# Will this change to a Trainium2 kernel pass its check?

The kernel runs 3 model parts in a row (bertb, ebf, cerebras) on the 8 cores of one Trainium2 chip. It is written with Tile and Bass and kept as a source tree under src/, which a build step joins into one file. The check builds it, runs it in the instruction-level simulator with the race detector on, and compares the outputs with a reference. The source before the change passes.

## The change

~~~diff
--- a/src/bertb/attention.py
+++ b/src/bertb/attention.py
@@ -1,6 +1,6 @@
 from src.bertb import qkv
 from src.bertb.config import HEADS, PARTS, T
-from src.common.attention import Group, Pipeline, Unit
+from src.common.attention_twice import Group, TwoPass
 from src.common.types import P
 def run(ctx):
     nc, mem = ctx.nc, ctx.mem
@@ -10,10 +10,9 @@
         mix = mem[f"b.mix{part}"]
         nc.gpsimd.memset(mix[64:, :, 1, :], 0.0)
         for head in range(HEADS):
-            units = [Unit(qT[:, head, start + i * P : start + (i + 1) * P], kT[:, head // 2, :]) for i in range(tiles)]
             base = head % 2 * 64
             out = mix[base : base + 64, :, head // 2, :].rearrange("p c (i u) -> p c i u", i=tiles)
-            groups.append(Group(units, [v[:, t, head, :] for t in range(T // P)], out, "(i c u) -> c i u", mix[:]))
-    pipe = Pipeline(ctx, "b", groups, qkv.values(ctx), P, T, ((0, 3), (3, 3)), 5, lambda u, c: ("dve", "act")[c])
-    pipe.run([qT[:], kT[:], v[:], ctx.consts.ident[:]])
+            values = [v[:, t, head, :] for t in range(T // P)]
+            groups.append(Group(qT[:, head, start : start + tiles * P], kT[:, head, :], 64 - base, values, out, "(i c u) -> c i u", mix[:]))
+    TwoPass(ctx, "b", groups, qkv.values(ctx), T).run([kT[:], v[:], ctx.consts.ident[:]], qT[:])
 
--- a/src/bertb/loads.py
+++ b/src/bertb/loads.py
@@ -11,13 +11,16 @@
             stream.load(tile, [(tile[:], part_rows(ctx, part).rearrange("(u h i) d -> h u i d", h=2, i=m)[h])])
             if h == 0 and part == "B":
                 weight(ctx, "b.wk", "bertb_w_k")
+                _columns(ctx)
+    for n in "qv":
+        weight(ctx, f"b.w{n}", f"bertb_w_{n}")
+    stream.load(mem["b.bv"], [repeated(mem["b.bv"], ins["bertb_b_v"])])
+def _columns(ctx):
+    ins = ctx.ins
     cols = ctx.share["b.cols"] = Columns(ctx, "b", {
         "q0": column(ins["bertb_b_q"][:P]), "q1": column(ins["bertb_b_q"][P:]),
         "k0": column(ins["bertb_b_k"][:P]), "k1": column(ins["bertb_b_k"][P:]), "up": spread(ins["bertb_b_up"])})
-    cols.load(ctx)
-    for n in "qv":
-        weight(ctx, f"b.w{n}", f"bertb_w_{n}")
-    stream.load(mem["b.bv"], [repeated(mem["b.bv"], ins["bertb_b_v"])])
+    ctx.stream.load(cols.raw, list(cols.loads()))
 def part_rows(ctx, part):
     x = ctx.ins["bertb_x"]
     return x[:A_TOKENS, :] if part == "A" else x[A_TOKENS:, :]
--- a/src/bertb/plan.py
+++ b/src/bertb/plan.py
@@ -11,12 +11,12 @@
         Buf("b.raw", (32,), "b.in", "b.qkv"),
         Buf("b.cols", (32,), "b.in", "b.up", F32),
         Buf("b.rows", (2, D), "b.in", "b.down", parts=1),
-        Buf("b.kT", (2, T), "b.qkv", "b.att"),
+        Buf("b.kT", (HEADS, T), "b.qkv", "b.att"),
         Buf("b.qT", (HEADS, T // 2), "b.qkv", "b.att"),
         Buf("b.v", (T // 128, HEADS, 128), "b.qkv", "b.att"),
-        *(Buf(f"b.p{i}", (T,), "b.att", "b.att") for i in range(4)),
         *(Buf(f"b.pT{i}", (T // 128, 384), "b.att", "b.att") for i in range(2)),
-        Buf("b.peak", (4,), "b.att", "b.att", F32),
+        Buf("b.part", (2, 3, 3), "b.att", "b.att", F32),
+        Buf("b.top", (2, 3), "b.att", "b.att"),
         *(Buf(f"b.{n}", (384,), "b.att", "b.att", F32, parts=64) for n in ("log", "inv")),
         Buf("b.wo", (8, D), "b.in", "b.mix"),
         Buf("b.wup", (KT, FF), "b.in", "b.up"),
--- a/src/bertb/qkv.py
+++ b/src/bertb/qkv.py
@@ -1,5 +1,5 @@
 import concourse.bass as bass
-from src.bertb.config import GROUP, KT, T
+from src.bertb.config import GROUP, HEADS, KT, T
 from src.common import evac
 from src.common.arena import Ring
 from src.common.attention import Values
@@ -10,9 +10,13 @@
 COLUMNS = ((0, "B", 0), (0, "A", 384), (1, "B", 640), (1, "A", 1024))
 HALF = T // 2
 def prepare(ctx):
-    ctx.nc.gpsimd.memset(ctx.mem["b.qT"][:], 0.0)
-    ctx.nc.gpsimd.memset(ctx.mem["b.kT"][64:, 1, :], 0.0)
-    ctx.nc.gpsimd.memset(ctx.mem["b.v"][:, :, :, 64:], 1.0)
+    nc, mem = ctx.nc, ctx.mem
+    nc.gpsimd.memset(mem["b.kT"][:], 0.0)
+    for head in range(HEADS):
+        row = 64 - head % 2 * 64
+        nc.gpsimd.memset(mem["b.kT"][row : row + 1, head, :], 1.0)
+    nc.gpsimd.memset(mem["b.qT"][:], 0.0)
+    nc.gpsimd.memset(mem["b.v"][:, :, :, 64:], 1.0)
 def run(ctx):
     mem, cols = ctx.mem, ctx.share["b.cols"]
     turns, acc = Ring(mem, (4, 5, 6, 7)), Ring(mem, (0, 1, 2, 3))
@@ -26,7 +30,9 @@
         n = tiles * P
         for slot, parts in ((0, P), (1, 64)):
             ps = _project(ctx, acc, "k", slot, parts, xT[:, :, start : start + n])
-            evac.add_bias(ctx.nc, "act", mem["b.kT"][:parts, slot, start : start + n], ps, cols.col(f"k{slot}", 0, parts))
+            for base in range(0, parts, 64):
+                out = mem["b.kT"][base : base + 64, 2 * slot + base // 64, start : start + n]
+                evac.add_bias(ctx.nc, "act", out, ps[base : base + 64], cols.col(f"k{slot}", 0, 64, base))
     own = HALF * (ctx.pid % 2)
     for start, n in ((384, 256), (0, 384)):
         for slot, parts in ((0, P), (1, 64)):
--- a/src/common/attention.py
+++ b/src/common/attention.py
@@ -1,7 +1,7 @@
 from dataclasses import dataclass
 from src.common import evac, softmax
 from src.common.matmul import accumulate, chunks
-from src.common.types import AF, ALU, BF16, P
+from src.common.types import BF16, P
 ENGINES = ("dve", "act")
 @dataclass
 class Unit:
@@ -167,10 +167,7 @@
     def _queue(self, engine):
         return self.nc.vector if engine == "dve" else self.nc.scalar
     def _value_copy(self, i):
-        out = self.values.out[i]
-        in_ = self._value_bank(i).rearrange("p t (h e) -> p t h e", h=out.shape[2])
-        self.nc.vector.wait_ge(self.sem["V"], i + 1)
-        self.nc.vector.tensor_tensor(out=out, in0=in_, in1=self.values.bias, op=ALU.add).then_inc(self.sem["B"], 1)
+        softmax.biased_values(self.nc, self.sem, i, self.values, self._value_bank(i))
     def _peak(self, u):
         nc, i = self.nc, u % 4
         nc.vector.wait_ge(self.sem["S"], u + 1)
@@ -195,19 +192,7 @@
             out = self.pT[g % 2][:, a : a + m, i * self.n : (i + 1) * self.n]
             evac.copy(self.nc, engine, out, self.t[:, :m, :]).then_inc(self.sem[engine], 1)
     def _invert(self, g):
-        nc, sem, width = self.nc, self.sem, len(self.groups[g].units) * self.n
-        nc.scalar.wait_ge(sem["A"], g + 1)
-        nc.scalar.activation(self.log[:64, :width], self.acc[64:, :width], AF.Ln).then_inc(sem["L"], 1)
-        nc.scalar.wait_ge(sem["L"], 2 * g + 1)
-        if g:
-            nc.scalar.wait_ge(sem["N"], g)
-        nc.scalar.activation(self.inv[:64, :width], self.log[:64, :width], AF.Exp, scale=-1.0).then_inc(sem["L"], 1)
+        softmax.invert_sums(self.nc, self.sem, g, self.acc, self.log, self.inv, len(self.groups[g].units) * self.n)
     def _normalize(self, g):
-        nc, group = self.nc, self.groups[g]
-        width = len(group.units) * self.n
-        nc.vector.wait_ge(self.sem["L"], 2 * g + 2)
-        left, right = group.order.split("->")
-        sizes = dict(zip(right.split(), group.out.shape[1:]))
-        in0, in1 = (ap[:64, :width].rearrange(f"p {left}-> p {right}", **sizes) for ap in (self.acc, self.inv))
-        nc.vector.tensor_tensor(out=group.out, in0=in0, in1=in1, op=ALU.mult).then_inc(self.sem["N"], 1)
+        softmax.scale_rows(self.nc, self.sem, g, self.groups[g], self.acc, self.inv, len(self.groups[g].units) * self.n)
 
--- /dev/null
+++ b/src/common/attention_twice.py
@@ -0,0 +1,182 @@
+from dataclasses import dataclass
+from src.common import softmax
+from src.common.matmul import accumulate, chunks
+from src.common.types import AF, ALU, AX, P
+@dataclass
+class Group:
+    q: object
+    k: object
+    row: int
+    v: list
+    out: object
+    order: str
+    tile: object
+    @property
+    def width(self):
+        return self.q.shape[1]
+    @property
+    def units(self):
+        return self.width // P
+class TwoPass:
+    RING = 3
+    SLOTS = ((3, 4), (5, 6))
+    def __init__(self, ctx, name, groups, values, keys):
+        self.ctx, self.nc, self.groups, self.values, self.keys = ctx, ctx.nc, groups, values, keys
+        mem, self.tiles = ctx.mem, keys // P
+        self.ring = [mem.bank(b, (P, 512)) for b in range(self.RING)]
+        self.slots = [mem.bank(a, (P, 1024)) for a, _ in self.SLOTS]
+        self.acc = mem.bank(7, (P, 512))
+        self.pT = [mem[f"{name}.pT{i}"] for i in range(2)]
+        self.part, self.top, self.log, self.inv = (mem[f"{name}.{n}"] for n in ("part", "top", "log", "inv"))
+        self.sem = {k: ctx.tc.alloc_semaphore(f"{name}_{k}") for k in "SMCXEALNVB"}
+        self.pieces = chunks(keys, 512)
+        self.entries = [e for g, x in enumerate(groups) for e in (*(("max", g, u, c) for u in range(x.units) for c in range(len(self.pieces))), ("row", g))]
+        self.entry = {e: n for n, e in enumerate(self.entries)}
+        self.steps = [(g, a, n) for g, x in enumerate(groups) for a, n in chunks(self.tiles, 1024 // (512 if x.width > 256 else 256))]
+        self.step = {(g, a): i for i, (g, a, _) in enumerate(self.steps)}
+    def run(self, reads, rows):
+        sem, groups = self.sem, len(self.groups)
+        done = {
+            (sem["S"], len(self.entries)): [*reads, self.top[:]], (sem["M"], len(self.entries)): [*(t[:] for t in self.ring), self.part[:]],
+            (sem["C"], groups): [], (sem["X"], len(self.steps)): [*reads, rows], (sem["E"], len(self.steps)): [t[:] for t in self.slots],
+            (sem["A"], groups): [*reads, *(t[:] for t in self.pT)], (sem["L"], 2 * groups): [self.log[:]],
+            (sem["N"], groups): [self.acc[:], self.inv[:]], (sem["V"], len(self.values.out)): self.values.reads,
+            (sem["B"], len(self.values.out)): self.values.reads}
+        for g, group in enumerate(self.groups):
+            done.setdefault((sem["N"], g + 1), []).append(group.tile)
+        with self.ctx.tc.tile_critical(name="attention_twice", done=done):
+            self._pe()
+            self._dve()
+            self._act()
+    def _first(self, g):
+        return [e for e in self.entries if e[1] == g and e[0] == "max"] if g < len(self.groups) else []
+    def _pe(self):
+        values = list(range(len(self.values.out)))
+        for n, e in enumerate(self._first(0)):
+            self._scores(e)
+            if n >= self.RING - 1 and values:
+                self._value(values.pop(0))
+        for i in values:
+            self._value(i)
+        self._row(0)
+        for g in range(len(self.groups)):
+            steps = [s for s in self.steps if s[0] == g]
+            ahead = self._first(g + 1)
+            share = -(-len(ahead) // max(1, len(steps) - 1))
+            for i, (_, a, n) in enumerate(steps):
+                self._second(g, a, n)
+                for e in ahead[i * share : (i + 1) * share]:
+                    self._scores(e)
+                if i:
+                    self._product(*steps[i - 1])
+            if g + 1 < len(self.groups):
+                self._row(g + 1)
+            self._product(*steps[-1])
+    def _dve(self):
+        values = list(range(len(self.values.out)))
+        for n, e in enumerate(self._first(0)):
+            self._peak(e)
+            if n >= self.RING - 1 and values:
+                self._value_copy(values.pop(0))
+        self._combine(0)
+        for i in values:
+            self._value_copy(i)
+        self._row_copy(0)
+        for g in range(len(self.groups)):
+            for e in self._first(g + 1):
+                self._peak(e)
+            if g + 1 < len(self.groups):
+                self._combine(g + 1)
+            if g:
+                self._normalize(g - 1)
+            if g + 1 < len(self.groups):
+                self._row_copy(g + 1)
+        self._normalize(len(self.groups) - 1)
+    def _act(self):
+        for g in range(len(self.groups)):
+            for i, s in enumerate([s for s in self.steps if s[0] == g]):
+                self._exp(*s)
+                if i == 0 and g:
+                    self._invert(g - 1)
+        self._invert(len(self.groups) - 1)
+    def _free(self, n):
+        if n >= self.RING:
+            self.nc.tensor.wait_ge(self.sem["M"], n - self.RING + 1)
+        return self.ring[n % self.RING]
+    def _scores(self, e):
+        _, g, u, c = e
+        n, (a, size), group = self.entry[e], self.pieces[c], self.groups[g]
+        out = self._free(n)[:, :size]
+        self.nc.tensor.matmul(out, lhsT=group.q[:, u * P : (u + 1) * P], rhs=group.k[:, a : a + size], start=True, stop=True).then_inc(self.sem["S"], 1)
+    def _peak(self, e):
+        _, g, u, c = e
+        n, size = self.entry[e], self.pieces[c][1]
+        self.nc.vector.wait_ge(self.sem["S"], n + 1)
+        out = self.part[:, g % 2, u, c : c + 1]
+        softmax.negative_peak(self.nc, out, self.ring[n % self.RING][:, :size]).then_inc(self.sem["M"], 1)
+    def _combine(self, g):
+        nc, units = self.nc, self.groups[g].units
+        nc.vector.wait_ge(self.sem["M"], self.entry["row", g])
+        nc.vector.tensor_reduce(out=self.top[:, g % 2, :units], in_=self.part[:, g % 2, :units, :], axis=AX.X, op=ALU.min).then_inc(self.sem["C"], 1)
+    def _row(self, g):
+        nc, group, n = self.nc, self.groups[g], self.entry["row", g]
+        out = self._free(n)
+        nc.tensor.wait_ge(self.sem["C"], g + 1)
+        for u in range(group.units):
+            mine = out[group.row : group.row + 1, u * P : (u + 1) * P]
+            last = nc.tensor.matmul(mine, lhsT=self.top[:, g % 2, u : u + 1], rhs=self.ctx.consts.ident[:], start=True, stop=True)
+        last.then_inc(self.sem["S"], 1)
+    def _row_copy(self, g):
+        nc, group, n = self.nc, self.groups[g], self.entry["row", g]
+        nc.vector.wait_ge(self.sem["S"], n + 1)
+        row = slice(group.row, group.row + 1)
+        nc.vector.tensor_copy(out=group.q[row, :], in_=self.ring[n % self.RING][row, : group.width]).then_inc(self.sem["M"], 1)
+    def _slot(self, g, a, n):
+        width = self.groups[g].width
+        part = 512 if width > 256 else 256
+        return self.slots[self.step[g, a] % 2][:, : n * part].rearrange("p (t w) -> p t w", w=part)[:, :, :width]
+    def _second(self, g, a, n):
+        nc, group, i = self.nc, self.groups[g], self.step[g, a]
+        if a == 0:
+            nc.tensor.wait_ge(self.sem["M"], self.entry["row", g] + 1)
+        if i >= 2:
+            nc.tensor.wait_ge(self.sem["E"], i - 1)
+        elif i == 0:
+            nc.tensor.wait_ge(self.sem["B"], len(self.values.out))
+        out = self._slot(g, a, n)
+        for t in range(n):
+            last = nc.tensor.matmul(out[:, t, :], lhsT=group.k[:, (a + t) * P : (a + t + 1) * P], rhs=group.q, start=True, stop=True)
+        last.then_inc(self.sem["X"], 1)
+    def _exp(self, g, a, n):
+        nc, i = self.nc, self.step[g, a]
+        nc.scalar.wait_ge(self.sem["X"], i + 1)
+        if a == 0 and g > 1:
+            nc.scalar.wait_ge(self.sem["A"], g - 1)
+        out = self.pT[g % 2][:, a : a + n, : self.groups[g].width]
+        nc.scalar.activation(out, self._slot(g, a, n), AF.Exp).then_inc(self.sem["E"], 1)
+    def _product(self, g, a, n):
+        nc, group = self.nc, self.groups[g]
+        nc.tensor.wait_ge(self.sem["E"], self.step[g, a] + 1)
+        if a == 0 and g:
+            nc.tensor.wait_ge(self.sem["N"], g)
+        for t in range(a, a + n):
+            last = nc.tensor.matmul(self.acc[:, : group.width], lhsT=group.v[t], rhs=self.pT[g % 2][:, t, : group.width], start=t == 0, stop=t == self.tiles - 1)
+        if a + n == self.tiles:
+            last.then_inc(self.sem["A"], 1)
+    def _invert(self, g):
+        softmax.invert_sums(self.nc, self.sem, g, self.acc, self.log, self.inv, self.groups[g].width)
+    def _normalize(self, g):
+        softmax.scale_rows(self.nc, self.sem, g, self.groups[g], self.acc, self.inv, self.groups[g].width)
+    def _value_bank(self, i):
+        _, tiles, heads, e = self.values.out[i].shape
+        bank = self.slots[i // 2 % 2][:, i % 2 * 512 : i % 2 * 512 + tiles * heads * e]
+        return bank.rearrange("p (t f) -> p t f", t=tiles)
+    def _value(self, i):
+        if i >= 4:
+            self.nc.tensor.wait_ge(self.sem["B"], i - 3)
+        for j, terms in enumerate(self.values.terms[i]):
+            last = accumulate(self.nc, self._value_bank(i)[:, j, :], terms)
+        last.then_inc(self.sem["V"], 1)
+    def _value_copy(self, i):
+        softmax.biased_values(self.nc, self.sem, i, self.values, self._value_bank(i))
+
--- a/src/common/params.py
+++ b/src/common/params.py
@@ -7,11 +7,14 @@
             self.at[key] = self.n
             self.n += v.shape[1] if len(v.shape) == 2 else v.shape[1] * v.shape[2]
         ctx.nc.gpsimd.memset(self.raw[:], 0.0)
-    def load(self, ctx):
+    def loads(self):
         for key, v in self.vectors.items():
             a, n = self.at[key], v.shape[1] if len(v.shape) == 2 else v.shape[1] * v.shape[2]
             out = self.raw[: v.shape[0], a : a + n]
-            ctx.nc.gpsimd.dma_start(out=out if len(v.shape) == 2 else out.rearrange("p (j m) -> p j m", m=v.shape[2]), in_=v)
+            yield (out if len(v.shape) == 2 else out.rearrange("p (j m) -> p j m", m=v.shape[2])), v
+    def load(self, ctx):
+        for out, in_ in self.loads():
+            ctx.nc.gpsimd.dma_start(out=out, in_=in_)
     def convert(self, ctx):
         ctx.nc.gpsimd.tensor_copy(out=self.cols[:, : self.n], in_=self.raw[:, : self.n])
     def col(self, key, m=0, parts=P, base=0):
--- a/src/common/softmax.py
+++ b/src/common/softmax.py
@@ -10,4 +10,22 @@
     return nc.vector.tensor_reduce(out=peak, in_=s, axis=AX.X, op=ALU.max, negate=True)
 def exp_rows(nc, p, s, peak, total=None):
     return nc.scalar.activation(p, s, AF.Exp, bias=peak, scale=1.0, accum_out=total)
+def biased_values(nc, sem, i, values, bank):
+    out = values.out[i]
+    nc.vector.wait_ge(sem["V"], i + 1)
+    in_ = bank.rearrange("p t (h e) -> p t h e", h=out.shape[2])
+    nc.vector.tensor_tensor(out=out, in0=in_, in1=values.bias, op=ALU.add).then_inc(sem["B"], 1)
+def invert_sums(nc, sem, g, acc, log, inv, width):
+    nc.scalar.wait_ge(sem["A"], g + 1)
+    nc.scalar.activation(log[:64, :width], acc[64:, :width], AF.Ln).then_inc(sem["L"], 1)
+    nc.scalar.wait_ge(sem["L"], 2 * g + 1)
+    if g:
+        nc.scalar.wait_ge(sem["N"], g)
+    nc.scalar.activation(inv[:64, :width], log[:64, :width], AF.Exp, scale=-1.0).then_inc(sem["L"], 1)
+def scale_rows(nc, sem, g, group, acc, inv, width):
+    nc.vector.wait_ge(sem["L"], 2 * g + 2)
+    left, right = group.order.split("->")
+    sizes = dict(zip(right.split(), group.out.shape[1:]))
+    in0, in1 = (ap[:64, :width].rearrange(f"p {left}-> p {right}", **sizes) for ap in (acc, inv))
+    nc.vector.tensor_tensor(out=group.out, in0=in0, in1=in1, op=ALU.mult).then_inc(sem["N"], 1)
 
~~~

## Review

No result has been printed yet; the diff replaces Pipeline with TwoPass in src/bertb/attention.py and changes the kT layout. How does the present Pipeline place its banks, semaphores and critical section, and which instructions does it order for PE, vector and scalar?

~~~text
$ cat -n src/common/attention.py | sed -n '1,80p'
1	from dataclasses import dataclass
2	from src.common import evac, softmax
3	from src.common.matmul import accumulate, chunks
4	from src.common.types import AF, ALU, BF16, P
5	ENGINES = ("dve", "act")
6	@dataclass
7	class Unit:
8	    q: object
9	    k: object
10	    extra: tuple = None
11	@dataclass
12	class Group:
13	    units: list
14	    v: list
15	    out: object
16	    order: str
17	    tile: object
18	@dataclass
19	class Values:
20	    terms: list
21	    out: list
22	    bias: object
23	    reads: list
24	class Pipeline:
25	    def __init__(self, ctx, name, groups, values, n, keys, slots, step, copier):
26	        self.ctx, self.nc, self.name, self.groups, self.values = ctx, ctx.nc, name, groups, values
27	        self.n, self.keys, self.copier = n, keys, copier
28	        self.units = [u for g in groups for u in g.units]
29	        self.starts = [sum(len(x.units) for x in groups[:g]) for g in range(len(groups) + 1)]
30	        self.pieces = chunks(keys // P, step)
31	        mem = ctx.mem
32	        self.s = [mem.bank(b, (n, width * 512)) for b, width in slots]
33	        self.turned, self.acc = mem.bank(6, (P, 512)), mem.bank(7, (P, 512))
34	        self.t = self.turned[:].bitcast(BF16)[:, : step * n].rearrange("p (j n) -> p j n", n=n)
35	        self.p = [mem[f"{name}.p{i}"] for i in range(4)]
36	        self.pT = [mem[f"{name}.pT{i}"] for i in range(2)]
37	        self.peak, self.log, self.inv = mem[f"{name}.peak"], mem[f"{name}.log"], mem[f"{name}.inv"]
38	        kinds = ("S", "M", "E", "T", "A", "L", "N", "V", "B", *ENGINES)
39	        self.sem = {k: ctx.tc.alloc_semaphore(f"{name}_{k}") for k in kinds}
40	        self.plan = self._products()
41	        self.copied = {}
42	        count = dict.fromkeys(ENGINES, 0)
43	        for u in range(len(self.units)):
44	            for c in range(len(self.pieces)):
45	                e = self._copier(u, c)
46	                count[e] += 1
47	                self.copied[u, c] = (e, count[e])
48	        self.count = count
49	    def run(self, reads):
50	        units, groups, sem, fills = len(self.units), len(self.groups), self.sem, len(self.values.out)
51	        done = {
52	            (sem["S"], units): reads, (sem["M"], units): [], (sem["E"], units): [self.peak[:], *(t[:] for t in self.s)],
53	            (sem["T"], units * len(self.pieces)): [t[:] for t in self.p], (sem["A"], groups): [*reads, *(t[:] for t in self.pT)],
54	            (sem["L"], 2 * groups): [self.log[:]], (sem["N"], groups): [self.acc[:], self.inv[:]],
55	            (sem["V"], fills): self.values.reads, (sem["B"], fills): self.values.reads}
56	        for e in ENGINES:
57	            done[sem[e], self.count[e]] = [self.turned[:]]
58	        for g, group in enumerate(self.groups):
59	            done.setdefault((sem["N"], g + 1), []).append(group.tile)
60	        with self.ctx.tc.tile_critical(name=f"{self.name}_attention", done=done):
61	            self._pe()
62	            self._dve()
63	            self._act()
64	    def _pe(self):
65	        ahead, count, pairs = len(self.s), len(self.units), len(self.values.out)
66	        half = (pairs + 1) // 2
67	        for u in range(ahead):
68	            self._scores(u)
69	        for i in range(half):
70	            self._value(i)
71	        self._scores(ahead)
72	        for i in range(half, pairs):
73	            self._value(i)
74	        for u in range(count):
75	            for c in range(len(self.pieces)):
76	                self._transposes(u, c)
77	                if c == 0 and u + ahead + 1 < count:
78	                    self._scores(u + ahead + 1)
79	            for piece in self.plan.get(u, ()):
80	                self._product(*piece)
~~~

The lines show Pipeline's constructor, done map and engine order, with banks 6 and 7 for turned and acc; the rest of the engine order was not shown. The new class hands done entries to tile_critical. How does src/bertb/qkv.py fill kT, qT and v, and what are its value terms and banks?

~~~text
$ cat -n src/bertb/qkv.py | sed -n '1,75p'
1	import concourse.bass as bass
2	from src.bertb.config import GROUP, KT, T
3	from src.common import evac
4	from src.common.arena import Ring
5	from src.common.attention import Values
6	from src.common.matmul import accumulate
7	from src.common.transpose import to_features
8	from src.common.types import P
9	from src.common.views import broadcast
10	COLUMNS = ((0, "B", 0), (0, "A", 384), (1, "B", 640), (1, "A", 1024))
11	HALF = T // 2
12	def prepare(ctx):
13	    ctx.nc.gpsimd.memset(ctx.mem["b.qT"][:], 0.0)
14	    ctx.nc.gpsimd.memset(ctx.mem["b.kT"][64:, 1, :], 0.0)
15	    ctx.nc.gpsimd.memset(ctx.mem["b.v"][:, :, :, 64:], 1.0)
16	def run(ctx):
17	    mem, cols = ctx.mem, ctx.share["b.cols"]
18	    turns, acc = Ring(mem, (4, 5, 6, 7)), Ring(mem, (0, 1, 2, 3))
19	    xT, count = mem["b.xT"], 0
20	    for half, part, start in COLUMNS:
21	        tiles = GROUP[part] // 2
22	        for i in range(tiles):
23	            a = start + i * P
24	            to_features(ctx, turns, mem[f"b.x{part}{half}"][:, i, :], xT[:, :, a : a + P], ("dve", "act")[count % 2])
25	            count += 1
26	        n = tiles * P
27	        for slot, parts in ((0, P), (1, 64)):
28	            ps = _project(ctx, acc, "k", slot, parts, xT[:, :, start : start + n])
29	            evac.add_bias(ctx.nc, "act", mem["b.kT"][:parts, slot, start : start + n], ps, cols.col(f"k{slot}", 0, parts))
30	    own = HALF * (ctx.pid % 2)
31	    for start, n in ((384, 256), (0, 384)):
32	        for slot, parts in ((0, P), (1, 64)):
33	            ps = _project(ctx, acc, "q", slot, parts, xT[:, :, bass.ds(own + start, n)])
34	            for base in range(0, parts, 64):
35	                out = mem["b.qT"][base : base + 64, 2 * slot + base // 64, start : start + n]
36	                evac.add_bias(ctx.nc, "dve", out, ps[base : base + 64], cols.col(f"q{slot}", 0, 64, base), 0.125)
37	def _project(ctx, acc, name, slot, parts, x):
38	    w, n = ctx.mem[f"b.w{name}"], x.shape[2]
39	    ps = acc.next(P, 384)[:parts, :n]
40	    accumulate(ctx.nc, ps, ((w[:, k, slot * P : slot * P + parts], x[:, k, :]) for k in range(KT)))
41	    return ps
42	def values(ctx):
43	    mem = ctx.mem
44	    tile = lambda t: [(mem["b.xT"][:, k, t * P : (t + 1) * P], mem["b.wv"][:, k, :]) for k in range(KT)]
45	    v, bias = mem["b.v"], mem["b.bv"][:].rearrange("p (h e) -> p h e", e=64)
46	    pairs = range(0, T // P, 2)
47	    out = [v[:, t : t + 2, :, :64] for t in pairs]
48	    return Values([[tile(t), tile(t + 1)] for t in pairs], out, broadcast(bias, 1, 2), [mem["b.xT"][:], mem["b.wv"][:], mem["b.bv"][:]])
~~~

The lines show five value pairs if T is 1280, and xT and kT written before attention. Hazards now open: PE product waiting on N while vector peaks wait on S; larger kT in SBUF; ring and slot banks; column loads on the stream; rows written into qT. What group order and widths does src/bertb/attention.py set?

~~~text
$ cat -n src/bertb/attention.py | sed -n '1,25p'
1	from src.bertb import qkv
2	from src.bertb.config import HEADS, PARTS, T
3	from src.common.attention import Group, Pipeline, Unit
4	from src.common.types import P
5	def run(ctx):
6	    nc, mem = ctx.nc, ctx.mem
7	    qT, kT, v = mem["b.qT"], mem["b.kT"], mem["b.v"]
8	    groups = []
9	    for part, start, tiles in PARTS:
10	        mix = mem[f"b.mix{part}"]
11	        nc.gpsimd.memset(mix[64:, :, 1, :], 0.0)
12	        for head in range(HEADS):
13	            units = [Unit(qT[:, head, start + i * P : start + (i + 1) * P], kT[:, head // 2, :]) for i in range(tiles)]
14	            base = head % 2 * 64
15	            out = mix[base : base + 64, :, head // 2, :].rearrange("p c (i u) -> p c i u", i=tiles)
16	            groups.append(Group(units, [v[:, t, head, :] for t in range(T // P)], out, "(i c u) -> c i u", mix[:]))
17	    pipe = Pipeline(ctx, "b", groups, qkv.values(ctx), P, T, ((0, 3), (3, 3)), 5, lambda u, c: ("dve", "act")[c])
18	    pipe.run([qT[:], kT[:], v[:], ctx.consts.ident[:]])
~~~

In the same step as the group order: the values of T, HEADS, PARTS and the body of chunks decide how many steps and score pieces each group has. Which lines of src/ define them, and does chunks split evenly or by full steps?

~~~text
$ grep -rnE '^(T|HEADS|PARTS|GROUP|KT|D|FF|A_TOKENS|P)\b.*=|def chunks|return \[\(.*(min|range)|yield .*min\(' src
src/ebf/config.py:1:T, D, FF, GATE, MUP = 768, 768, 3072, 1536, 1536
src/ebf/config.py:2:HEADS, HD = 3, 64
src/ebf/config.py:3:KT = D // 128
src/ebf/config.py:5:GROUP = 6
src/common/matmul.py:6:def chunks(n, step):
src/common/matmul.py:7:    return [(a, min(step, n - a)) for a in range(0, n, step)]
src/common/types.py:7:P = 128
src/cerebras/config.py:1:T, D, FF, HALF = 256, 1536, 6144, 768
src/cerebras/config.py:4:KT = D // 128
src/bertb/config.py:1:T, D, FF = 1280, 768, 3072
src/bertb/config.py:2:HEADS, HD = 3, 64
src/bertb/config.py:3:KT = D // 128
src/bertb/config.py:4:A_TOKENS, B_TOKENS = 512, 768
src/bertb/config.py:6:GROUP = {"A": 4, "B": 6}
src/bertb/config.py:7:PARTS = (("A", 384, 2), ("B", 0, 3))
~~~

PARTS puts three width-256 groups before three width-384 groups, and chunks takes full steps: 3 steps, then 5 steps per group. In group 3, PE would issue 6 of 9 scores ahead before its first product waits N >= 3. The build could still fail first: what lifetimes does src/bertb/plan.py give kT and its neighbours?

~~~text
$ cat -n src/bertb/plan.py | sed -n '1,50p'
1	from src.bertb.config import A, A_TOKENS, B, B_TOKENS, D, FF, GROUP, HEADS, KT, T
2	from src.common.arena import Buf
3	from src.common.types import F32
4	STAGES = ("b.in", "b.qkv", "b.att", "b.mix", "b.up", "b.down")
5	def buffers():
6	    out = [
7	        *(Buf(f"b.x{part}{half}", (m // 2, D), "b.in", "b.qkv") for half in range(2) for part, m in GROUP.items()),
8	        Buf("b.xT", (KT, T), "b.in", "b.att"),
9	        *(Buf(f"b.w{n}", (KT, HEADS * 64), "b.in", "b.att") for n in "qkv"),
10	        Buf("b.bv", (HEADS * 64,), "b.in", "b.att"),
11	        Buf("b.raw", (32,), "b.in", "b.qkv"),
12	        Buf("b.cols", (32,), "b.in", "b.up", F32),
13	        Buf("b.rows", (2, D), "b.in", "b.down", parts=1),
14	        Buf("b.kT", (2, T), "b.qkv", "b.att"),
15	        Buf("b.qT", (HEADS, T // 2), "b.qkv", "b.att"),
16	        Buf("b.v", (T // 128, HEADS, 128), "b.qkv", "b.att"),
17	        *(Buf(f"b.p{i}", (T,), "b.att", "b.att") for i in range(4)),
18	        *(Buf(f"b.pT{i}", (T // 128, 384), "b.att", "b.att") for i in range(2)),
19	        Buf("b.peak", (4,), "b.att", "b.att", F32),
20	        *(Buf(f"b.{n}", (384,), "b.att", "b.att", F32, parts=64) for n in ("log", "inv")),
21	        Buf("b.wo", (8, D), "b.in", "b.mix"),
22	        Buf("b.wup", (KT, FF), "b.in", "b.up"),
23	        Buf("b.wdown", (FF // 128, D), "b.in", "b.down"),
24	        Buf("b.hid", (FF // 128, A + B), "b.up", "b.down"),
25	        Buf("b.x1T", (KT, A + B), "b.mix", "b.up"),
26	        *(Buf(f"b.{n}", (D,), "b.in", "b.mix", parts=B) for n in ("ga", "ba")),
27	        *(Buf(f"b.{n}", (D,), "b.in", "b.down", parts=B) for n in ("gm", "bm")),
28	    ]
29	    for part, tokens, own in (("A", A_TOKENS, A), ("B", B_TOKENS, B)):
30	        out += [
31	            Buf(f"b.mix{part}", (8, 2, own // 2), "b.att", "b.mix"),
32	            Buf(f"b.got{part}", (2, 8, own // 2), "b.att", "b.mix"),
33	            Buf(f"b.own{part}", (D,), "b.in", "b.mix", parts=own),
34	            Buf(f"b.r{part}", (D,), "b.mix", "b.down", F32, parts=own),
35	            Buf(f"b.h{part}", (D,), "b.mix", "b.up", parts=own),
36	            Buf(f"b.y{part}", (D,), "b.down", "e.merge", parts=own),
37	            Buf(f"b.small{part}", (16,), "b.mix", "b.down", F32, parts=own),
38	        ]
39	    return out
~~~

Placement by src/common/arena.py, named in the imports of src/bertb/qkv.py, decides whether a larger b.kT fits. Where does src/ define the arena's limit, its placement of Buf and its phase order, the bank method and the critical section's done argument?

~~~text
$ grep -rnE 'class |def |tile_critical|LIMIT|SBUF|raise |assert |KB|\* 1024' src/common/arena.py
4:SBUF_BYTES = 212_800
9:class Buf:
17:    def nbytes(self):
22:def assign(bufs, stages):
25:    assert len(spans) == len(bufs) and all(a <= b for a, b in spans.values())
33:    raise AssertionError(f"arena: {worst.name} ({worst.nbytes} B) does not fit in {worst.first}..{worst.last}")
34:def _place(order, spans):
44:        if spot + b.nbytes > SBUF_BYTES:
49:class Arena:
50:    def __init__(self, tc, stack, bufs, stages):
56:    def __getitem__(self, name):
61:    def fresh(self, name):
64:    def bank(self, first, shape, dtype=F32):
67:class Ring:
68:    def __init__(self, arena, slots):
70:    def next(self, *shape, dtype=F32):
~~~

The two printed results give SBUF_BYTES 212_800 and lifetimes: b.kT grows by 2560 B over b.qkv to b.att while four b.p tiles of 2560 B leave b.att. How does src/common/arena.py choose offsets, and what would bank return for a 1024-column slot?

~~~text
$ cat -n src/common/arena.py | sed -n '1,76p'
1	from dataclasses import dataclass
2	from random import Random
3	from src.common.types import BF16, F32, P, size_of
4	SBUF_BYTES = 212_800
5	BANK_BYTES = 2048
6	TRIES = 400
7	BANKS = 8
8	@dataclass(frozen=True)
9	class Buf:
10	    name: str
11	    free: tuple
12	    first: str
13	    last: str
14	    dtype: object = BF16
15	    parts: int = P
16	    @property
17	    def nbytes(self):
18	        n = size_of(self.dtype)
19	        for f in self.free:
20	            n *= f
21	        return -(-n // 32) * 32
22	def assign(bufs, stages):
23	    at = {s: i for i, s in enumerate(stages)}
24	    spans = {b.name: (at[b.first], at[b.last]) for b in bufs}
25	    assert len(spans) == len(bufs) and all(a <= b for a, b in spans.values())
26	    order, dice, worst = sorted(bufs, key=lambda b: (-b.nbytes, b.name)), Random(1), None
27	    for _ in range(TRIES):
28	        offsets, worst = _place(order, spans)
29	        if worst is None:
30	            return offsets
31	        order.remove(worst)
32	        order.insert(dice.randrange(max(1, len(order) // 2)), worst)
33	    raise AssertionError(f"arena: {worst.name} ({worst.nbytes} B) does not fit in {worst.first}..{worst.last}")
34	def _place(order, spans):
35	    placed, offsets = [], {}
36	    for b in order:
37	        first, last = spans[b.name]
38	        spot = 0
39	        for low, high, a, z in sorted(placed):
40	            if a <= last and first <= z:
41	                if spot + b.nbytes <= low:
42	                    break
43	                spot = max(spot, high)
44	        if spot + b.nbytes > SBUF_BYTES:
45	            return None, b
46	        placed.append((spot, spot + b.nbytes, first, last))
47	        offsets[b.name] = spot
48	    return offsets, None
49	class Arena:
50	    def __init__(self, tc, stack, bufs, stages):
51	        self.offsets = assign(bufs, stages)
52	        self.bufs = {b.name: b for b in bufs}
53	        self.sbuf = stack.enter_context(tc.sbuf_pool(name="arena", bufs=1))
54	        self.psum = stack.enter_context(tc.psum_pool(name="banks", bufs=1))
55	        self.tiles, self.count = {}, 0
56	    def __getitem__(self, name):
57	        if name not in self.tiles:
58	            b = self.bufs[name]
59	            self.tiles[name] = self.sbuf.tile([b.parts, *b.free], b.dtype, name=name.replace(".", "_"), offset=self.offsets[name])
60	        return self.tiles[name]
61	    def fresh(self, name):
62	        self.tiles.pop(name, None)
63	        return self[name]
64	    def bank(self, first, shape, dtype=F32):
65	        self.count += 1
66	        return self.psum.tile(list(shape), dtype, name=f"bank{first}_{self.count}", offset=first * BANK_BYTES)
67	class Ring:
68	    def __init__(self, arena, slots):
69	        self.arena, self.slots, self.turn = arena, list(slots), 0
70	    def next(self, *shape, dtype=F32):
71	        slot = self.slots[self.turn % len(self.slots)]
72	        self.turn += 1
73	        return self.arena.fresh(slot) if isinstance(slot, str) else self.arena.bank(slot, shape, dtype)
~~~

In the same step as the arena lines: other tensors may live across the b stages and leave less room. Which Buf lines, stage tuples and widths in src/ name a b stage, and which code assigns the stage order of the whole kernel?

~~~text
$ grep -rnE '"b\.(in|qkv|att|mix|up|down)"|STAGES|^A, B|^(A|B) =' src
src/ebf/plan.py:4:STAGES = ("e.x", "e.in", "e.qkv", "e.att", "e.conv", "e.mix", "e.merge", "e.up", "e.down")
src/ebf/plan.py:8:        Buf("e.raw", (112,), "b.in", "b.mix"),
src/ebf/plan.py:9:        Buf("e.cols", (112,), "b.in", "e.down", F32),
src/ebf/plan.py:10:        Buf("t.raw", (120,), "b.in", "b.mix"),
src/ebf/plan.py:11:        Buf("t.cols", (120,), "b.in", "b.up", F32),
src/ebf/plan.py:12:        Buf("e.diag", ((TAPS + MERGE_TAPS) * m, 128), "b.up", "e.merge"),
src/ebf/plan.py:13:        Buf("e.flip", (TILE,), "b.in", "e.att"),
src/ebf/plan.py:14:        Buf("e.mask", (WIN + 8 * OWN,), "b.in", "e.merge"),
src/ebf/plan.py:15:        Buf("e.bias", (HEADS, TILES, T), "b.mix", "e.att", parts=TILE),
src/ebf/plan.py:16:        *(Buf(f"e.w{n}", (KT, HEADS * 64), "b.mix", "e.att") for n in "qkv"),
src/ebf/plan.py:17:        Buf("e.rows", (2, D), "b.in", "e.down", parts=1),
src/ebf/plan.py:18:        Buf("e.bv", (HEADS * 64,), "b.in", "e.att"),
src/ebf/plan.py:19:        Buf("e.win1", (KT, GATE), "b.att", "e.in"),
src/ebf/plan.py:20:        Buf("e.win0", (KT, GATE), "b.mix", "e.in"),
src/ebf/plan.py:22:        Buf("e.wout", (m, D), "b.down", "e.conv"),
src/ebf/plan.py:26:        Buf("e.xn", (D,), "b.down", "e.x", parts=OWN),
src/ebf/plan.py:27:        Buf("e.xnT", (KT, OWN), "b.down", "e.in"),
src/ebf/plan.py:28:        Buf("e.xh", (10, KT, OWN), "b.down", "e.in"),
src/ebf/plan.py:56:        Buf("e.small", (16,), "b.down", "e.down", F32, parts=OWN),
src/schedule.py:10:STAGES = (*b_plan.STAGES, *e_plan.STAGES, *c_plan.STAGES)
src/schedule.py:12:    return [*consts.buffers(STAGES[0], STAGES[-1]), *b_plan.buffers(), *e_plan.buffers(), *c_plan.buffers()]
src/schedule.py:15:        mem = Arena(tc, stack, buffers(), STAGES)
src/cerebras/plan.py:4:STAGES = ("c.x", "c.qkv", "c.att", "c.proj", "c.norm", "c.up", "c.down", "c.out")
src/cerebras/plan.py:11:        Buf("c.raw", (64,), "b.in", "b.mix"),
src/cerebras/plan.py:12:        Buf("c.cols", (64,), "b.in", "c.up", F32),
src/cerebras/plan.py:14:        Buf("c.rows", (2, COLS), "b.in", "c.out", parts=1),
src/bertb/config.py:5:A, B = 64, 96
src/bertb/plan.py:4:STAGES = ("b.in", "b.qkv", "b.att", "b.mix", "b.up", "b.down")
src/bertb/plan.py:7:        *(Buf(f"b.x{part}{half}", (m // 2, D), "b.in", "b.qkv") for half in range(2) for part, m in GROUP.items()),
src/bertb/plan.py:8:        Buf("b.xT", (KT, T), "b.in", "b.att"),
src/bertb/plan.py:9:        *(Buf(f"b.w{n}", (KT, HEADS * 64), "b.in", "b.att") for n in "qkv"),
src/bertb/plan.py:10:        Buf("b.bv", (HEADS * 64,), "b.in", "b.att"),
src/bertb/plan.py:11:        Buf("b.raw", (32,), "b.in", "b.qkv"),
src/bertb/plan.py:12:        Buf("b.cols", (32,), "b.in", "b.up", F32),
src/bertb/plan.py:13:        Buf("b.rows", (2, D), "b.in", "b.down", parts=1),
src/bertb/plan.py:14:        Buf("b.kT", (2, T), "b.qkv", "b.att"),
src/bertb/plan.py:15:        Buf("b.qT", (HEADS, T // 2), "b.qkv", "b.att"),
src/bertb/plan.py:16:        Buf("b.v", (T // 128, HEADS, 128), "b.qkv", "b.att"),
src/bertb/plan.py:17:        *(Buf(f"b.p{i}", (T,), "b.att", "b.att") for i in range(4)),
src/bertb/plan.py:18:        *(Buf(f"b.pT{i}", (T // 128, 384), "b.att", "b.att") for i in range(2)),
(56 lines in all)
~~~

Arena shares bytes by stage only, and the b.att set loses the 10240 B of the four b.p tiles while b.kT adds 2560 B, so the fit looks likely. The changed column load goes through stream.load, whose code has not been shown. Where do src/ lines define load on the stream and its order of waits, queue and tile?

~~~text
$ grep -rnE 'class Stream|def load|def weight|def _|dma_start|wait_ge|tile_critical|\.stream *=|Stream\(' src/common
src/common/params.py:3:    def __init__(self, ctx, prefix, vectors):
src/common/params.py:10:    def load(self, ctx):
src/common/params.py:14:            ctx.nc.gpsimd.dma_start(out=out if len(v.shape) == 2 else out.rearrange("p (j m) -> p j m", m=v.shape[2]), in_=v)
src/common/arena.py:34:def _place(order, spans):
src/common/arena.py:50:    def __init__(self, tc, stack, bufs, stages):
src/common/arena.py:56:    def __getitem__(self, name):
src/common/arena.py:68:    def __init__(self, arena, slots):
src/common/stream.py:3:class Stream:
src/common/stream.py:4:    def __init__(self, ctx):
src/common/stream.py:7:    def load(self, tile, pieces, after=None):
src/common/stream.py:11:        with tc.tile_critical(name=f"load{self.turn}", done={(sem, 16 * len(pieces)): [tile[:]]}):
src/common/stream.py:19:                queue.dma_start(out=out, in_=in_).then_inc(sem, 16)
src/common/consts.py:7:    def __init__(self, ctx):
src/common/attention.py:25:    def __init__(self, ctx, name, groups, values, n, keys, slots, step, copier):
src/common/attention.py:60:        with self.ctx.tc.tile_critical(name=f"{self.name}_attention", done=done):
src/common/attention.py:64:    def _pe(self):
src/common/attention.py:83:    def _dve(self):
src/common/attention.py:100:    def _act(self):
src/common/attention.py:111:    def _ended(self, step, count):
src/common/attention.py:114:    def _scores(self, u):
src/common/attention.py:117:            self.nc.tensor.wait_ge(self.sem["E"], u - ahead + 1)
src/common/attention.py:119:    def _value(self, i):
src/common/attention.py:121:            self.nc.tensor.wait_ge(self.sem["B"], i - 1)
src/common/attention.py:125:    def _value_bank(self, i):
src/common/attention.py:128:    def _transposes(self, u, c):
src/common/attention.py:133:            nc.tensor.wait_ge(self.sem[e], n)
src/common/attention.py:135:            nc.tensor.wait_ge(self.sem["B"], len(self.values.out))
src/common/attention.py:136:        nc.tensor.wait_ge(self.sem["E"], u + 1)
src/common/attention.py:141:    def _products(self):
src/common/attention.py:149:    def _product(self, g, first, count):
src/common/attention.py:156:                    nc.tensor.wait_ge(self.sem[e], n)
src/common/attention.py:158:                nc.tensor.wait_ge(self.sem["N"], g)
src/common/attention.py:160:                nc.tensor.wait_ge(self.sem["B"], len(self.values.out))
src/common/attention.py:165:    def _copier(self, u, c):
src/common/attention.py:167:    def _queue(self, engine):
src/common/attention.py:169:    def _value_copy(self, i):
src/common/attention.py:172:        self.nc.vector.wait_ge(self.sem["V"], i + 1)
src/common/attention.py:174:    def _peak(self, u):
src/common/attention.py:176:        nc.vector.wait_ge(self.sem["S"], u + 1)
src/common/attention.py:178:    def _exp(self, u):
(52 lines in all)
~~~

In the same step as the stream search: the rule by which a critical section with a done map is ordered and released was not in any printed line. Which lib files define tile_critical and its done argument, and where are they?

~~~text
$ grep -rnE 'def tile_critical|done\b.*(:|=)' lib/concourse
(library or docs, not printed)
~~~

The src search placed Stream.load at src/common/stream.py lines 7 to 19, and the lib search pointed to lib/concourse/tile_rust.pyi at line 849 for tile_critical. What does its done argument demand of the semaphores and tiles, and could the build refuse the new map?

~~~text
$ cat -n lib/concourse/tile_rust.pyi | sed -n '849,925p'
(library or docs, not printed)
~~~

In the same step as the tile_critical text: the column loads now go through Stream.load, with five vectors in one call. How many increments does src/common/stream.py expect per load, and which queues and waits does it use?

~~~text
$ cat -n src/common/stream.py | sed -n '1,30p'
1	from src.common.order import depend
2	RING = 12
3	class Stream:
4	    def __init__(self, ctx):
5	        self.ctx, self.turn, self.last = ctx, 0, None
6	        self.sems = [ctx.tc.alloc_semaphore(f"stream{i}") for i in range(RING)]
7	    def load(self, tile, pieces, after=None):
8	        tc, queue = self.ctx.tc, self.ctx.nc.sync
9	        sem = self.sems[self.turn % RING]
10	        self.turn += 1
11	        with tc.tile_critical(name=f"load{self.turn}", done={(sem, 16 * len(pieces)): [tile[:]]}):
12	            section = tc.active_crit_inst
13	            if self.last is not None:
14	                depend(self.ctx, section, self.last, sync=False)
15	            if after is not None:
16	                depend(self.ctx, section, after.ins, sync=True)
17	            self.last = section
18	            for out, in_ in pieces:
19	                queue.dma_start(out=out, in_=in_).then_inc(sem, 16)
20	    def run(self, loads, after=None):
21	        for tile, pieces in loads:
22	            self.load(tile, pieces, after)
~~~

The Stream lines show each load's done count as 16 per piece; the tile_critical stub shows only the type of done, not its rule. PARTS and chunks give group 3 five steps and nine score pieces ahead. Does the check stop with PE at N >= 3 and vector at S >= 38?

## Verdict

1. The change replaces Pipeline with TwoPass and widens b.kT. Order inside its critical section rests on the semaphores in attention_twice.py.
2. PARTS (config.py line 7) gives groups 0-2 width 256 and groups 3-5 width 384. chunks (matmul.py line 7) gives 3 steps for width 256, 5 for width 384.
3. Heaviest risk: in PE iteration g=3, ahead holds 3 units x 3 pieces = 9 scores, and share = ceil(9/4) = 3. Steps 0 and 1 issue 6; then _product(3, 0, 2) waits N >= 3, ahead of the last 3 scores.
4. Vector iteration g=3 runs all 9 _peak calls of group 4 and _combine(4) before _normalize(2), which makes N = 3. Entries before group 4: 3 x 7 + 10 = 31, so the seventh peak waits S >= 38; PE has reached 31 + 6 = 37. Each waits for the other. Groups 1 and 2 escape: shares 3 and 5 issue 6 and 9 scores by step 1.
5. Closed: ring reuse waits M; part and top reuse follow S after the row; slots 3-4 and 5-6 reuse wait E and B; bank 7 waits N.
6. Memory: b.kT adds 2560 B, four b.p tiles free 10240 B in b.att; a fit is likely, not fully summed.
7. Open: the done rule of tile_critical and the earlier column load; refusal or a race there is weighed as unlikely.

Forecast: deadlock.

## The check

~~~text
tile_stack_bertb_ebf_cerebras.py: 45 modules, 1682 lines
E   concourse.bass_interp.DeadlockException: Deadlock detected!
Core 7 deadlocked waiting for Sem120 (b_N), sem=2 is_ge 3 in I-6139
Core 7 deadlocked waiting for Sem144 (PE_88), sem=132 is_ge 168 in I-5575
Core 7 deadlocked waiting for Sem116 (b_X), sem=11 is_ge 12 in I-1034
Core 7 deadlocked waiting for Sem120 (b_N), sem=2 is_ge 3 in I-738
Core 7 deadlocked waiting for Sem113 (b_S), sem=37 is_ge 38 in I-956
(cores stuck: [0, 1, 2, 3, 4, 5, 6, 7]; every core's waits and its program are in check.log)
1 failed
~~~

## Finding the cause

The run deadlocked: core 7 waits b_N at 2 for 3 and b_S at 37 for 38, which are the terms given in the trace. Two instructions, I-738 and I-6139, wait on b_N. Which engines and source lines does check.log attach to these waits?

~~~text
$ grep -rnE 'I-(738|956|1034|6139|5575)\b|Core 0 deadlocked|attention_twice' check.log
18: Core 7 deadlocked waiting for Sem120 (b_N), sem=2 is_ge 3 in instruction I-6139
19: Core 7 deadlocked waiting for Sem144 (PE_88), sem=132 is_ge 168 in instruction I-5575
20: Core 7 deadlocked waiting for Sem116 (b_X), sem=11 is_ge 12 in instruction I-1034
21: Core 7 deadlocked waiting for Sem120 (b_N), sem=2 is_ge 3 in instruction I-738
22: Core 7 deadlocked waiting for Sem113 (b_S), sem=37 is_ge 38 in instruction I-956
72: critical_504_attention_twice_inner:
201: I-3558:  PE br target=tile_context_88_test_tile_stack_bertb_ebf_cerebras_after_critical_504_attention_twice  layer=timed_kernel
202: I-3559: DVE br target=tile_context_88_test_tile_stack_bertb_ebf_cerebras_after_critical_504_attention_twice  layer=timed_kernel
203: I-3560: ACT br target=tile_context_88_test_tile_stack_bertb_ebf_cerebras_after_critical_504_attention_twice  layer=timed_kernel
204: tile_context_88_test_tile_stack_bertb_ebf_cerebras_after_critical_504_attention_twice:
3869: Core 0 deadlocked waiting for Sem120 (b_N), sem=2 is_ge 3 in instruction I-6139
3870: Core 0 deadlocked waiting for Sem144 (PE_88), sem=132 is_ge 168 in instruction I-5575
3871: Core 0 deadlocked waiting for Sem116 (b_X), sem=11 is_ge 12 in instruction I-1034
3872: Core 0 deadlocked waiting for Sem120 (b_N), sem=2 is_ge 3 in instruction I-738
3873: Core 0 deadlocked waiting for Sem113 (b_S), sem=37 is_ge 38 in instruction I-956
3923: critical_504_attention_twice_inner:
4052: I-3558:  PE br target=tile_context_88_test_tile_stack_bertb_ebf_cerebras_after_critical_504_attention_twice  layer=timed_kernel
4053: I-3559: DVE br target=tile_context_88_test_tile_stack_bertb_ebf_cerebras_after_critical_504_attention_twice  layer=timed_kernel
4054: I-3560: ACT br target=tile_context_88_test_tile_stack_bertb_ebf_cerebras_after_critical_504_attention_twice  layer=timed_kernel
4055: tile_context_88_test_tile_stack_bertb_ebf_cerebras_after_critical_504_attention_twice:
4230: Core 5 deadlocked waiting for Sem120 (b_N), sem=2 is_ge 3 in instruction I-6139
4231: Core 5 deadlocked waiting for Sem144 (PE_88), sem=132 is_ge 168 in instruction I-5575
4232: Core 5 deadlocked waiting for Sem116 (b_X), sem=11 is_ge 12 in instruction I-1034
4233: Core 5 deadlocked waiting for Sem120 (b_N), sem=2 is_ge 3 in instruction I-738
4234: Core 5 deadlocked waiting for Sem113 (b_S), sem=37 is_ge 38 in instruction I-956
4284: critical_504_attention_twice_inner:
4303: Core 1 deadlocked waiting for Sem120 (b_N), sem=2 is_ge 3 in instruction I-6139
4304: Core 1 deadlocked waiting for Sem144 (PE_88), sem=132 is_ge 168 in instruction I-5575
(121 lines in all)
~~~

In the same step as the log search: a cure should move only the order of scale_rows on the vector queue. Which lines in src/ increment or wait on N, and which of them belong to TwoPass?

~~~text
$ grep -rnE 'sem\["[NL]"\]|scale_rows|invert_sums|_normalize\(|_invert\(' src
src/common/attention.py:54:            (sem["L"], 2 * groups): [self.log[:]], (sem["N"], groups): [self.acc[:], self.inv[:]],
src/common/attention.py:59:            done.setdefault((sem["N"], g + 1), []).append(group.tile)
src/common/attention.py:99:                self._normalize(g)
src/common/attention.py:108:                self._invert(g)
src/common/attention.py:158:                nc.tensor.wait_ge(self.sem["N"], g)
src/common/attention.py:194:    def _invert(self, g):
src/common/attention.py:195:        softmax.invert_sums(self.nc, self.sem, g, self.acc, self.log, self.inv, len(self.groups[g].units) * self.n)
src/common/attention.py:196:    def _normalize(self, g):
src/common/attention.py:197:        softmax.scale_rows(self.nc, self.sem, g, self.groups[g], self.acc, self.inv, len(self.groups[g].units) * self.n)
src/common/softmax.py:18:def invert_sums(nc, sem, g, acc, log, inv, width):
src/common/softmax.py:20:    nc.scalar.activation(log[:64, :width], acc[64:, :width], AF.Ln).then_inc(sem["L"], 1)
src/common/softmax.py:21:    nc.scalar.wait_ge(sem["L"], 2 * g + 1)
src/common/softmax.py:23:        nc.scalar.wait_ge(sem["N"], g)
src/common/softmax.py:24:    nc.scalar.activation(inv[:64, :width], log[:64, :width], AF.Exp, scale=-1.0).then_inc(sem["L"], 1)
src/common/softmax.py:25:def scale_rows(nc, sem, g, group, acc, inv, width):
src/common/softmax.py:26:    nc.vector.wait_ge(sem["L"], 2 * g + 2)
src/common/softmax.py:30:    nc.vector.tensor_tensor(out=group.out, in0=in0, in1=in1, op=ALU.mult).then_inc(sem["N"], 1)
src/common/attention_twice.py:42:            (sem["A"], groups): [*reads, *(t[:] for t in self.pT)], (sem["L"], 2 * groups): [self.log[:]],
src/common/attention_twice.py:43:            (sem["N"], groups): [self.acc[:], self.inv[:]], (sem["V"], len(self.values.out)): self.values.reads,
src/common/attention_twice.py:46:            done.setdefault((sem["N"], g + 1), []).append(group.tile)
src/common/attention_twice.py:91:                self._normalize(g - 1)
src/common/attention_twice.py:94:        self._normalize(len(self.groups) - 1)
src/common/attention_twice.py:100:                    self._invert(g - 1)
src/common/attention_twice.py:101:        self._invert(len(self.groups) - 1)
src/common/attention_twice.py:161:            nc.tensor.wait_ge(self.sem["N"], g)
src/common/attention_twice.py:166:    def _invert(self, g):
src/common/attention_twice.py:167:        softmax.invert_sums(self.nc, self.sem, g, self.acc, self.log, self.inv, self.groups[g].width)
src/common/attention_twice.py:168:    def _normalize(self, g):
src/common/attention_twice.py:169:        softmax.scale_rows(self.nc, self.sem, g, self.groups[g], self.acc, self.inv, self.groups[g].width)
~~~

In the same step as the two searches: the new file now stands in src/, so its line numbers can be named. In src/common/attention_twice.py, which lines set the order of PE, vector and scalar, and does the text match the diff?

~~~text
$ cat -n src/common/attention_twice.py | sed -n '52,111p'
52	        return [e for e in self.entries if e[1] == g and e[0] == "max"] if g < len(self.groups) else []
53	    def _pe(self):
54	        values = list(range(len(self.values.out)))
55	        for n, e in enumerate(self._first(0)):
56	            self._scores(e)
57	            if n >= self.RING - 1 and values:
58	                self._value(values.pop(0))
59	        for i in values:
60	            self._value(i)
61	        self._row(0)
62	        for g in range(len(self.groups)):
63	            steps = [s for s in self.steps if s[0] == g]
64	            ahead = self._first(g + 1)
65	            share = -(-len(ahead) // max(1, len(steps) - 1))
66	            for i, (_, a, n) in enumerate(steps):
67	                self._second(g, a, n)
68	                for e in ahead[i * share : (i + 1) * share]:
69	                    self._scores(e)
70	                if i:
71	                    self._product(*steps[i - 1])
72	            if g + 1 < len(self.groups):
73	                self._row(g + 1)
74	            self._product(*steps[-1])
75	    def _dve(self):
76	        values = list(range(len(self.values.out)))
77	        for n, e in enumerate(self._first(0)):
78	            self._peak(e)
79	            if n >= self.RING - 1 and values:
80	                self._value_copy(values.pop(0))
81	        self._combine(0)
82	        for i in values:
83	            self._value_copy(i)
84	        self._row_copy(0)
85	        for g in range(len(self.groups)):
86	            for e in self._first(g + 1):
87	                self._peak(e)
88	            if g + 1 < len(self.groups):
89	                self._combine(g + 1)
90	            if g:
91	                self._normalize(g - 1)
92	            if g + 1 < len(self.groups):
93	                self._row_copy(g + 1)
94	        self._normalize(len(self.groups) - 1)
95	    def _act(self):
96	        for g in range(len(self.groups)):
97	            for i, s in enumerate([s for s in self.steps if s[0] == g]):
98	                self._exp(*s)
99	                if i == 0 and g:
100	                    self._invert(g - 1)
101	        self._invert(len(self.groups) - 1)
102	    def _free(self, n):
103	        if n >= self.RING:
104	            self.nc.tensor.wait_ge(self.sem["M"], n - self.RING + 1)
105	        return self.ring[n % self.RING]
106	    def _scores(self, e):
107	        _, g, u, c = e
108	        n, (a, size), group = self.entry[e], self.pieces[c], self.groups[g]
109	        out = self._free(n)[:, :size]
110	        self.nc.tensor.matmul(out, lhsT=group.q[:, u * P : (u + 1) * P], rhs=group.k[:, a : a + size], start=True, stop=True).then_inc(self.sem["S"], 1)
111	    def _peak(self, e):
~~~

The printed log lines name no engine for I-738, I-956 and I-1034; by the code, the wait on S is DVE's and the wait on X is ACT's. The grep shows scale_rows (softmax.py line 30) as the one increment of N, and TwoPass reaches it at lines 91 and 94. Does running line 91 before the peaks let the whole kernel end and match the reference?

I-738 on PE is the first product of group 3, waiting b_N >= 3 (attention_twice.py line 161). I-956 on DVE is the seventh peak of group 4, waiting b_S >= 38. Group 3 has 5 steps, so share at line 65 is ceil(9/4) = 3, and PE has issued 31 + 6 = 37 entries before the product at line 71. The last 3 scores stand behind that product. On DVE, lines 86-91 place all 9 peaks of group 4 before _normalize(2), the call that raises N to 3. ACT's I-1034 waits for X behind PE. The order of lines 86-91, new in this change, set it off; groups with 3 steps issue all their scores before their first product.

~~~diff
--- a/src/common/attention_twice.py
+++ b/src/common/attention_twice.py
@@ -83,12 +83,12 @@
             self._value_copy(i)
         self._row_copy(0)
         for g in range(len(self.groups)):
+            if g:
+                self._normalize(g - 1)
             for e in self._first(g + 1):
                 self._peak(e)
             if g + 1 < len(self.groups):
                 self._combine(g + 1)
-            if g:
-                self._normalize(g - 1)
             if g + 1 < len(self.groups):
                 self._row_copy(g + 1)
         self._normalize(len(self.groups) - 1)
~~~

The check passes. _normalize(g - 1) needs L from _invert(g - 1), which ACT runs after the first exp of group g; that exp needs the first second pass, which needs the row copy of group g, already done on DVE. PE therefore gets N before its first product, and no cycle remains.

~~~text
tile_stack_bertb_ebf_cerebras.py: 45 modules, 1682 lines
Relative error of output 0 in the simulator: 2.595e-03
Relative error of output 1 in the simulator: 4.676e-03
Relative error of output 2 in the simulator: 5.336e-03
1 passed
~~~

The fix was run again with one part left out at a time (lines of the changed kernel):
- src/common/attention_twice.py:86: needed; without it: E   concourse._compat.FailWithoutRetryException: tile_critical(done=...) section critical_504_attention_twice (traced at src/common/attention_twice.py:47): no instruction of the body reads or writes b
- src/common/attention_twice.py:90: needed; without it: E   AssertionError: tile_critical(done=...) (traced at src/common/attention_twice.py:47): the body adds 11 to Sem120 (b_N), but done= lists 6

## Why

In src/common/attention_twice.py, PE's first product of group 3 waits for b_N >= 3, and the last three scores of group 4 come after it on PE. DVE had all nine peaks of group 4 queued before _normalize(2), the call that raises b_N to 3. Group 3 has five steps, so share is three, and PE had issued 31 + 6 = 37 entries. The run stopped with b_N at 2 of 3 and b_S at 37 of 38. Moving _normalize(g - 1) before the peaks, with nothing else changed, made the check pass. In these runs, the kernel deadlocked where DVE's increment of b_N stood behind a wait for scores that PE had queued after its own wait for that increment, and it passed once that increment stood ahead of those peaks.

Read before the verdict: src/common/attention.py:1-80, src/bertb/qkv.py:1-75, src/bertb/attention.py:1-25, src/bertb/plan.py:1-50, src/common/arena.py:1-76, lib/concourse/tile_rust.pyi:849-925, src/common/stream.py:1-30.
